# Will this change to a Trainium2 kernel pass its check?

The kernel runs 3 model parts in a row (ast, sdxl, stablelm) on the 8 cores of one Trainium2 chip. It is written with Tile and Bass and kept as a source tree under src/, which a build step joins into one file. The check builds it, runs it in the instruction-level simulator with the race detector on, and compares the outputs with a reference. The source before the change passes.

## The change

~~~diff
--- a/src/common/heads.py
+++ b/src/common/heads.py
@@ -30,14 +30,4 @@
         return view[..., bass.ds(at, self.whole)]
     def middle(self, view):
         return view[..., self.whole : self.whole + HEAD]
-def turn_values(env, vt, slots, cuts):
-    rows = vt.shape[0]
-    turned = env.arena.psum("one", [PART, len(cuts), rows], BF16)
-    for b, (at, size) in enumerate(cuts):
-        env.nc.tensor.transpose(turned[:size, b, :], vt[:, at : at + size], env.tile("ident")[:rows, :rows])
-    whole = sum(size == cuts[0][1] for _, size in cuts)
-    for parts, part in ((cuts[0][1], slice(0, whole)), (cuts[-1][1], slice(whole, len(cuts)))):
-        if part.start < part.stop:
-            src = turned[:parts, part, :].rearrange("p b (n e) -> p b n e", e=HEAD)
-            env.nc.vector.tensor_copy(env.tile("v")[:parts, part, slots, :HEAD], src)
 
--- a/src/common/matmul.py
+++ b/src/common/matmul.py
@@ -1,21 +1,5 @@
-from src.common.shapes import F32, PART
 def accumulate(env, out, pairs):
     last = len(pairs) - 1
     for i, (lhs, rhs) in enumerate(pairs):
         env.nc.tensor.matmul(out, lhsT=lhs, rhs=rhs, start=i == 0, stop=i == last)
-class Wide:
-    def __init__(self, env, rows, count, size):
-        assert count <= 2 and size <= 512
-        self.env, self.rows, self.count, self.size = env, rows, count, size
-        self.tile = env.arena.psum("wide", [PART, 2, 512], F32)
-    def fill(self, lhs, rhs, depth):
-        for i in range(self.count):
-            accumulate(self.env, self.piece(i), [(lhs(k), rhs(k, i)) for k in range(depth)])
-        return self
-    def piece(self, i, rows=None):
-        return self.tile[rows or slice(0, self.rows), i, : self.size]
-    def part(self, rows=None):
-        return self.tile[rows or slice(0, self.rows), : self.count, : self.size]
-    def split(self, ap):
-        return ap.rearrange("p (i s) -> p i s", s=self.size)
 
--- a/src/common/project.py
+++ /dev/null
@@ -1,5 +0,0 @@
-from src.common.matmul import Wide
-from src.common.shapes import SHARD
-def weights_first(env, weight, cols, depth, moving, pieces=2, size=4 * SHARD):
-    return Wide(env, cols.stop - cols.start, pieces, size).fill(lambda k: weight[:, k, cols], moving, depth)
-
--- a/src/common/softmax.py
+++ b/src/common/softmax.py
@@ -1,33 +1,21 @@
-from src.common.matmul import Wide
-from src.common.shapes import ACT, ALU, AXIS, F32, HEAD, PART
-def masked(env, psum, lhs, rhs, at, mask):
-    size = mask.shape[1]
-    env.nc.tensor.matmul(psum, lhsT=lhs, rhs=rhs, start=True, stop=False)
-    env.nc.tensor.matmul(psum[:, at : at + size], lhsT=env.tile("ident")[:size, :size], rhs=mask, start=False, stop=True)
-def negated_max(env, out, scores, axis=AXIS.XY):
-    env.nc.vector.tensor_reduce(out=out, in_=scores, axis=axis, op=ALU.max, negate=True)
-def to_row(env, columns, out):
-    row, at = env.arena.psum("one", [PART, 512], F32), 0
-    for column in columns:
-        size = column.shape[0]
-        env.nc.tensor.matmul(row[:1, at : at + size], lhsT=column, rhs=env.tile("ident")[:size, :size], start=True, stop=True)
-        at += size
-    env.nc.vector.tensor_copy(out, row[:1, :at])
+from src.common.shapes import ACT, ALU, AXIS
+def negated_max(env, out, scores):
+    env.nc.vector.tensor_reduce(out=out, in_=scores, axis=AXIS.X, op=ALU.max, negate=True)
 def exponential(env, out, scores):
     env.nc.scalar.activation(out, scores, ACT.Exp)
-def mix(env, out, rinv, blocks):
-    n = out.shape[1] if len(out.shape) == 2 else out.shape[1] * out.shape[2]
-    sums = env.arena.psum("one", [PART, 512], F32)
-    for b, (values, weights, first) in enumerate(blocks):
-        env.nc.tensor.matmul(sums[:, first:n], lhsT=values, rhs=weights, start=b == 0, stop=b == len(blocks) - 1)
-    inverse = rinv[:, :n]
-    env.nc.scalar.activation(inverse, sums[HEAD:, :n], ACT.Ln)
-    env.nc.scalar.activation(inverse, inverse, ACT.Exp, scale=-1.0)
-    shape = (lambda ap: ap) if len(out.shape) == 2 else (lambda ap: ap.rearrange("p (s t) -> p s t", t=out.shape[2]))
-    env.nc.vector.tensor_tensor(out=out, in0=shape(sums[:HEAD, :n]), in1=shape(inverse), op=ALU.mult)
-def wide_scores(env, rows, lhs, rhs, pieces, size):
-    scores = Wide(env, rows, pieces, size)
-    for i in range(pieces):
-        env.nc.tensor.matmul(scores.piece(i), lhsT=lhs(i), rhs=rhs(i), start=True, stop=True)
-    return scores
+def find_max(s, out, scores, axis, made):
+    return s.do("dve", s.env.nc.vector.tensor_reduce, out=out, in_=scores, axis=axis, op=ALU.max, negate=True, needs=(made,))
+def turn_maxima(s, banks, bank, columns, out, found):
+    ident, row, at = s.env.tile("ident"), banks.flat(bank)[:1, :], 0
+    for i, column in enumerate(columns):
+        size = column.shape[0]
+        turned = s.matmul(row[:, at : at + size], column, ident[:size, :size], needs=(found, *banks.needs(bank)), mark=i == len(columns) - 1)
+        at += size
+    token = s.do("dve", s.env.nc.vector.tensor_copy, out, row[:, :at], needs=(turned,))
+    banks.release(bank, 1, token)
+    return token
+def log_of_sums(s, out, sums, *needs):
+    return s.do("act", s.env.nc.scalar.activation, out, sums, ACT.Ln, needs=needs)
+def inverse_from_log(s, out, log):
+    return s.do("act", s.env.nc.scalar.activation, out, out, ACT.Exp, scale=-1.0, needs=(log,))
 
--- a/src/common/units.py
+++ b/src/common/units.py
@@ -1,6 +1,7 @@
 from src.common.arena import Buffer
 from src.common.heads import HALF, UNIT
 from src.common.shapes import ACT, ALU, AXIS, BF16, F32, HEAD, PART, TOKENS
+from src.common.softmax import find_max, inverse_from_log, log_of_sums, turn_maxima
 BUFS = 2
 BLOCKS, CUTS = TOKENS // PART, UNIT // PART
 def buffers(first, last):
@@ -28,17 +29,12 @@
         needs = (*u.ready_q, *u.ready_k, *self.banks.needs(bank, 2))
         for h in (0, 1):
             made = s.matmul(out[:, h, :], q, k[:, h * half : (h + 1) * half], needs=needs, mark=h == 1)
-        least = self.work("neg", i)[:, b : b + 1]
-        self.least = s.do("dve", self.env.nc.vector.tensor_reduce, out=least, in_=out, axis=AXIS.XY, op=ALU.max, negate=True, needs=(made,))
+        self.least = find_max(s, self.work("neg", i)[:, b : b + 1], out, AXIS.XY, made)
         self.banks.release(bank, 2, self.least)
     def turn(self, i):
-        s, env, bank = self.s, self.env, 7
-        neg, row = self.work("neg", i), self.banks.flat(bank)[:1, :UNIT]
-        needs = (self.least, *self.banks.needs(bank))
-        for b in range(CUTS):
-            turned = s.matmul(row[:, b * PART : (b + 1) * PART], neg[:, b : b + 1], env.tile("ident")[:], needs=needs, mark=b == CUTS - 1)
-        self.row[i] = s.do("dve", env.nc.vector.tensor_copy, env.tile("q")[HEAD : HEAD + 1, self.units[i].unit, :], row, needs=(turned,))
-        self.banks.release(bank, 1, self.row[i])
+        columns = [self.work("neg", i)[:, b : b + 1] for b in range(CUTS)]
+        row = self.env.tile("q")[HEAD : HEAD + 1, self.units[i].unit, :]
+        self.row[i] = turn_maxima(self.s, self.banks, 7, columns, row, self.least)
     def weigh(self, i, j):
         s, u, bank = self.s, self.units[i], 4
         out, k = self.banks.view(bank, 2)[:, :, :UNIT], self.env.tile("k")[:, u.slot, :]
@@ -55,11 +51,10 @@
         needs = (self.weighed[i, j], *u.ready_v, *(self.banks.needs(bank) if j == 0 else ()))
         self.summed[i] = s.accumulate(out, pairs, needs, j == 0, 2 * j + 2 == BLOCKS, 2 * j + 2 == BLOCKS)
     def log(self, i):
-        sums, needs = self.banks.flat(6)[HEAD:, :UNIT], (self.summed[i], self.mixed.get(i - BUFS))
-        self.logs = self.s.do("act", self.env.nc.scalar.activation, self.work("rinv", i)[:], sums, ACT.Ln, needs=needs)
+        sums = self.banks.flat(6)[HEAD:, :UNIT]
+        self.logs = log_of_sums(self.s, self.work("rinv", i)[:], sums, self.summed[i], self.mixed.get(i - BUFS))
     def invert(self, i):
-        rinv = self.work("rinv", i)[:]
-        self.inverse = self.s.do("act", self.env.nc.scalar.activation, rinv, rinv, ACT.Exp, scale=-1.0, needs=(self.logs,))
+        self.inverse = inverse_from_log(self.s, self.work("rinv", i)[:], self.logs)
     def divide(self, i):
         s, by_core, bank = self.s, "p (s t) -> p s t", 6
         sums, inverse = (ap.rearrange(by_core, t=HALF) for ap in (self.banks.flat(bank)[:HEAD, :UNIT], self.work("rinv", i)[:]))
--- a/src/sdxl/cross.py
+++ b/src/sdxl/cross.py
@@ -1,7 +1,7 @@
 from src.common import rows as output
 from src.common.follow import Follow
 from src.common.matmul import accumulate
-from src.common.shapes import ALU, AXIS, BF16, F32, HEAD, PART, SHARD
+from src.common.shapes import ALU, BF16, F32, HEAD, PART, SHARD
 from src.common.heads import HIGH, LOW, SCALE
 from src.common.softmax import exponential, negated_max
 from src.sdxl import config as cfg, mlp
@@ -31,7 +31,7 @@
         scores = env.arena.psum("one", [PART, per, cfg.MEM], F32)
         for j, n in enumerate(some):
             env.nc.tensor.matmul(scores[:SHARD, j, :], lhsT=q[:HEAD, n % 2, n // 2, :], rhs=key(env, n)[:HEAD], start=True, stop=True)
-        negated_max(env, neg[:, some[0] : some[-1] + 1], scores[:SHARD, : len(some), :], AXIS.X)
+        negated_max(env, neg[:, some[0] : some[-1] + 1], scores[:SHARD, : len(some), :])
 def rows(env, half):
     q, neg, here = env.tile("s.cq"), env.tile("s.cneg"), slice(half * PER, (half + 1) * PER)
     for o, copy in ((0, env.nc.vector.tensor_copy), (1, env.nc.scalar.copy)):
--- a/src/stablelm/causal.py
+++ b/src/stablelm/causal.py
@@ -1,4 +1,5 @@
-from src.common.shapes import ACT, ALU, AXIS, HEAD, PART
+from src.common.shapes import ACT, ALU, AXIS, HEAD
+from src.common.softmax import find_max, inverse_from_log, log_of_sums, turn_maxima
 from src.stablelm import config as cfg
 from src.stablelm.plan import ROWS
 N = cfg.TOKENS
@@ -19,19 +20,14 @@
         out = self.banks.flat(bank)[:size, : at + size]
         q, k = self.env.tile("q")[:, i, at : at + size], self.env.tile("k")[:, i, : at + size]
         made = self.masked(out, q, k, at, 0, (self.ready["q", i], self.ready["k", i], *self.banks.needs(bank)))
-        neg = self.least_of(i, b)[:size]
-        self.least[i] = s.do("dve", self.env.nc.vector.tensor_reduce, out=neg, in_=out, axis=AXIS.X, op=ALU.max, negate=True, needs=(made,))
+        self.least[i] = find_max(s, self.least_of(i, b)[:size], out, AXIS.X, made)
         self.banks.release(bank, 1, self.least[i])
     def least_of(self, i, b):
         column = i % 2 * len(ROWS) + b
         return self.env.tile(f"neg{i // 2}")[:, column : column + 1]
     def turn(self, i):
-        s, bank = self.s, 1
-        row, needs = self.banks.flat(bank)[:1, :N], (self.least[i], *self.banks.needs(bank))
-        for b, (at, size) in enumerate(ROWS):
-            turned = s.matmul(row[:, at : at + size], self.least_of(i, b)[:size], self.ident[:size, :size], needs=needs, mark=b == len(ROWS) - 1)
-        self.row[i] = s.do("dve", self.env.nc.vector.tensor_copy, self.env.tile("q")[HEAD : HEAD + 1, i, :N], row, needs=(turned,))
-        self.banks.release(bank, 1, self.row[i])
+        columns = [self.least_of(i, b)[:size] for b, (_, size) in enumerate(ROWS)]
+        self.row[i] = turn_maxima(self.s, self.banks, 1, columns, self.env.tile("q")[HEAD : HEAD + 1, i, :N], self.least[i])
     def place(self, i, b):
         first = 2 + i % 2 * 2
         return (first, 0) if b == 0 else (first + 1, (b - 1) * LATE)
@@ -56,8 +52,7 @@
             self.summed[i] = s.matmul(self.banks.flat(bank)[:, at:N], self.env.tile("v")[:size, b, i, :], weights[:size, b, at:N], b == 0, last, needs, last)
     def divide(self, i):
         s, nc, rinv, sums = self.s, self.env.nc, self.work("rinv", i)[:, :N], self.banks.flat(6 + i % 2)
-        log = s.do("act", nc.scalar.activation, rinv, sums[HEAD:, :N], ACT.Ln, needs=(self.summed[i], self.mixed.get(i - 2)))
-        inverse = s.do("act", nc.scalar.activation, rinv, rinv, ACT.Exp, scale=-1.0, needs=(log,))
+        inverse = inverse_from_log(s, rinv, log_of_sums(s, rinv, sums[HEAD:, :N], self.summed[i], self.mixed.get(i - 2)))
         self.mixed[i] = s.do("dve", nc.vector.tensor_tensor, out=self.outs[i], in0=sums[:HEAD, :N], in1=rinv, op=ALU.mult, needs=(inverse,))
         self.banks.release(6 + i % 2, 1, self.mixed[i], inverse)
     def scores(self, i):
~~~

## Review

The diff deletes turn_values, Wide, weights_first, masked, to_row, mix and wide_scores and moves the reduce, turn and log steps into src/common/softmax.py. Does any line of src/ still name a deleted function, or a softmax import that the change drops?

~~~text
$ grep -rnE 'turn_values|Wide|weights_first|masked|to_row|mix\(|wide_scores|negated_max|common\.softmax|common\.matmul|common\.project|import softmax|import matmul|import project' src
src/sdxl/cross.py:3:from src.common.matmul import accumulate
src/sdxl/cross.py:6:from src.common.softmax import exponential, negated_max
src/sdxl/cross.py:34:        negated_max(env, neg[:, some[0] : some[-1] + 1], scores[:SHARD, : len(some), :], AXIS.X)
src/sdxl/cross.py:51:def mix(env, half):
src/sdxl/cross.py:76:    mix(env, 0)
src/sdxl/cross.py:79:    mix(env, 1)
src/sdxl/memory.py:1:from src.common.matmul import accumulate
src/common/project.py:1:from src.common.matmul import Wide
src/common/project.py:3:def weights_first(env, weight, cols, depth, moving, pieces=2, size=4 * SHARD):
src/common/project.py:4:    return Wide(env, cols.stop - cols.start, pieces, size).fill(lambda k: weight[:, k, cols], moving, depth)
src/common/matmul.py:6:class Wide:
src/common/softmax.py:1:from src.common.matmul import Wide
src/common/softmax.py:3:def masked(env, psum, lhs, rhs, at, mask):
src/common/softmax.py:7:def negated_max(env, out, scores, axis=AXIS.XY):
src/common/softmax.py:9:def to_row(env, columns, out):
src/common/softmax.py:18:def mix(env, out, rinv, blocks):
src/common/softmax.py:28:def wide_scores(env, rows, lhs, rhs, pieces, size):
src/common/softmax.py:29:    scores = Wide(env, rows, pieces, size)
src/common/heads.py:33:def turn_values(env, vt, slots, cuts):
src/stablelm/causal.py:13:    def masked(self, out, lhs, rhs, at, kind, needs):
src/stablelm/causal.py:21:        made = self.masked(out, q, k, at, 0, (self.ready["q", i], self.ready["k", i], *self.banks.needs(bank)))
src/stablelm/causal.py:44:            made.append(self.masked(outs[b], self.env.tile("k")[:, i, at : at + size], self.env.tile("q")[:, i, at:N], 0, 1, needs))
~~~

The grep lists the deleted functions used only by each other; the masked in causal.py is its own method, and cross.py keeps accumulate, exponential and negated_max. Hazards in the diff: bank release or needs in turn_maxima, shape or size differences, lost PART and AXIS imports. What do the callers in src/stablelm/causal.py, seen in the diff, hold for size, bank and order?

~~~text
$ cat -n src/stablelm/causal.py | sed -n '1,80p'
1	from src.common.shapes import ACT, ALU, AXIS, HEAD, PART
2	from src.stablelm import config as cfg
3	from src.stablelm.plan import ROWS
4	N = cfg.TOKENS
5	LATE = 256
6	class Heads:
7	    def __init__(self, s, banks, ready, outs):
8	        self.s, self.env, self.banks, self.ready, self.outs = s, s.env, banks, ready, outs
9	        self.mask, self.ident = s.env.tile("l.mask"), s.env.tile("ident")
10	        self.least, self.row, self.weighed, self.summed, self.mixed = {}, {}, {}, {}, {}
11	    def work(self, name, i):
12	        return self.env.tile(f"{name}{i % 2}")
13	    def masked(self, out, lhs, rhs, at, kind, needs):
14	        size = out.shape[0]
15	        self.s.matmul(out, lhs, rhs, True, False, needs)
16	        return self.s.matmul(out[:, at : at + size], self.ident[:size, :size], self.mask[:size, kind, :size], False, True, mark=True)
17	    def score(self, i, b):
18	        s, (at, size), bank = self.s, ROWS[b], b % 2 if i < 2 else 0
19	        out = self.banks.flat(bank)[:size, : at + size]
20	        q, k = self.env.tile("q")[:, i, at : at + size], self.env.tile("k")[:, i, : at + size]
21	        made = self.masked(out, q, k, at, 0, (self.ready["q", i], self.ready["k", i], *self.banks.needs(bank)))
22	        neg = self.least_of(i, b)[:size]
23	        self.least[i] = s.do("dve", self.env.nc.vector.tensor_reduce, out=neg, in_=out, axis=AXIS.X, op=ALU.max, negate=True, needs=(made,))
24	        self.banks.release(bank, 1, self.least[i])
25	    def least_of(self, i, b):
26	        column = i % 2 * len(ROWS) + b
27	        return self.env.tile(f"neg{i // 2}")[:, column : column + 1]
28	    def turn(self, i):
29	        s, bank = self.s, 1
30	        row, needs = self.banks.flat(bank)[:1, :N], (self.least[i], *self.banks.needs(bank))
31	        for b, (at, size) in enumerate(ROWS):
32	            turned = s.matmul(row[:, at : at + size], self.least_of(i, b)[:size], self.ident[:size, :size], needs=needs, mark=b == len(ROWS) - 1)
33	        self.row[i] = s.do("dve", self.env.nc.vector.tensor_copy, self.env.tile("q")[HEAD : HEAD + 1, i, :N], row, needs=(turned,))
34	        self.banks.release(bank, 1, self.row[i])
35	    def place(self, i, b):
36	        first = 2 + i % 2 * 2
37	        return (first, 0) if b == 0 else (first + 1, (b - 1) * LATE)
38	    def weigh(self, i):
39	        s, weights, outs, made = self.s, self.work("weights", i), [], []
40	        for b, (at, size) in enumerate(ROWS):
41	            bank, column = self.place(i, b)
42	            outs.append(self.banks.flat(bank)[:size, column : column + N - at])
43	            needs = (self.row[i], *(self.banks.needs(bank) if column == 0 else ()))
44	            made.append(self.masked(outs[b], self.env.tile("k")[:, i, at : at + size], self.env.tile("q")[:, i, at:N], 0, 1, needs))
45	        for b, (at, size) in enumerate(ROWS):
46	            needs = (made[0] if b == 0 else made[-1], self.summed.get(i - 2))
47	            token = s.do("act", self.env.nc.scalar.activation, weights[:size, b, at:N], outs[b], ACT.Exp, needs=needs)
48	            self.weighed[i, b] = token
49	        for b in range(len(ROWS)):
50	            self.banks.release(self.place(i, b)[0], 1, token)
51	    def sum(self, i):
52	        s, weights, bank = self.s, self.work("weights", i), 6 + i % 2
53	        for b, (at, size) in enumerate(ROWS):
54	            needs = (self.weighed[i, b], self.ready["v", i // 2], *(self.banks.needs(bank) if b == 0 else ()))
55	            last = b == len(ROWS) - 1
56	            self.summed[i] = s.matmul(self.banks.flat(bank)[:, at:N], self.env.tile("v")[:size, b, i, :], weights[:size, b, at:N], b == 0, last, needs, last)
57	    def divide(self, i):
58	        s, nc, rinv, sums = self.s, self.env.nc, self.work("rinv", i)[:, :N], self.banks.flat(6 + i % 2)
59	        log = s.do("act", nc.scalar.activation, rinv, sums[HEAD:, :N], ACT.Ln, needs=(self.summed[i], self.mixed.get(i - 2)))
60	        inverse = s.do("act", nc.scalar.activation, rinv, rinv, ACT.Exp, scale=-1.0, needs=(log,))
61	        self.mixed[i] = s.do("dve", nc.vector.tensor_tensor, out=self.outs[i], in0=sums[:HEAD, :N], in1=rinv, op=ALU.mult, needs=(inverse,))
62	        self.banks.release(6 + i % 2, 1, self.mixed[i], inverse)
63	    def scores(self, i):
64	        for b in range(len(ROWS)):
65	            self.score(i, b)
66	    def run(self):
67	        assert len(self.outs) == 4
68	        self.turn(0)
69	        self.weigh(0)
70	        self.score(2, 0)
71	        self.turn(1)
72	        self.score(2, 1)
73	        self.weigh(1)
74	        self.score(2, 2)
75	        self.sum(0)
76	        self.turn(2)
77	        self.score(3, 0)
78	        self.divide(0)
79	        self.weigh(2)
80	        self.score(3, 1)
~~~

Lines 28-34 of src/stablelm/causal.py compute the bank needs once before three or more matmuls; turn_maxima calls banks.needs inside the loop, so a stateful needs would differ. Where are needs, release, flat, do, matmul and the new function names defined, and who else calls needs or release?

~~~text
$ grep -rnE 'def (needs|release|flat|view|do|matmul|accumulate|find_max|turn_maxima|log_of_sums|inverse_from_log|exponential)\b|find_max|turn_maxima|log_of_sums|inverse_from_log|banks\.(needs|release)' src
src/sdxl/attention.py:30:        banks.release(4, 2, keys[1])
src/sdxl/attention.py:31:        banks.release(6, 2, queries[3])
src/sdxl/attention.py:32:        banks.release(2, 2, keys[2], queries[4])
src/common/products.py:17:                    needs = (*ready(k), *(banks.needs(job.bank + i) if begin else ()))
src/common/norm.py:33:            token = self.s.matmul(out, normed[:, k * PART : (k + 1) * PART], ident[: self.rows, : self.rows], needs=(*needs, *self.banks.needs(banks[i % 2])), mark=last)
src/common/norm.py:46:            self.banks.release(bank, 1, token)
src/common/section.py:51:    def do(self, engine, call, *args, needs=(), **kwargs):
src/common/section.py:57:    def matmul(self, out, lhs, rhs, start=True, stop=True, needs=(), mark=False):
src/common/section.py:62:    def accumulate(self, out, pairs, needs=(), start=True, stop=True, mark=True):
src/common/units.py:28:        needs = (*u.ready_q, *u.ready_k, *self.banks.needs(bank, 2))
src/common/units.py:33:        self.banks.release(bank, 2, self.least)
src/common/units.py:37:        needs = (self.least, *self.banks.needs(bank))
src/common/units.py:41:        self.banks.release(bank, 1, self.row[i])
src/common/units.py:47:            made = s.matmul(out[:, n, :], k[:, at : at + PART], self.env.tile("q")[:, u.unit, :], needs=(self.row[i], *self.banks.needs(bank, 2)), mark=n == 1)
src/common/units.py:50:        self.banks.release(bank, 2, token)
src/common/units.py:55:        needs = (self.weighed[i, j], *u.ready_v, *(self.banks.needs(bank) if j == 0 else ()))
src/common/units.py:68:        self.banks.release(bank, 1, self.mixed[i], self.inverse)
src/common/banks.py:8:    def view(self, bank, count=1):
src/common/banks.py:13:    def flat(self, bank):
src/common/banks.py:15:    def needs(self, bank, count=1):
src/common/banks.py:17:    def release(self, bank, count, *tokens):
src/common/mlp.py:14:            self.banks.release(bank, 2, token)
src/common/mlp.py:22:            self.banks.release(bank, 2, token)
src/common/mlp.py:40:            banks.release(bank, 2, token)
src/common/matmul.py:2:def accumulate(env, out, pairs):
src/common/softmax.py:16:def exponential(env, out, scores):
src/common/qkv.py:22:    banks.release(bank, 2, flat)
src/common/qkv.py:30:            turned = s.matmul(out[:, b, :], vt[:rows, at : at + PART], env.tile("ident")[:rows, :rows], needs=(flat, *banks.needs(spare)), mark=b == half - 1)
src/common/qkv.py:33:        banks.release(spare, 1, tokens[-1])
src/ast/attention.py:40:            banks.release(0, 1, turned)
src/ast/attention.py:45:        banks.release(4, 2, *keys)
src/ast/attention.py:46:        banks.release(6, 2, *queries)
src/build.py:175:    def needs(a, b, seen):  # whether loading a needs b loaded first
src/stablelm/causal.py:21:        made = self.masked(out, q, k, at, 0, (self.ready["q", i], self.ready["k", i], *self.banks.needs(bank)))
src/stablelm/causal.py:24:        self.banks.release(bank, 1, self.least[i])
src/stablelm/causal.py:30:        row, needs = self.banks.flat(bank)[:1, :N], (self.least[i], *self.banks.needs(bank))
src/stablelm/causal.py:34:        self.banks.release(bank, 1, self.row[i])
src/stablelm/causal.py:43:            needs = (self.row[i], *(self.banks.needs(bank) if column == 0 else ()))
src/stablelm/causal.py:50:            self.banks.release(self.place(i, b)[0], 1, token)
src/stablelm/causal.py:54:            needs = (self.weighed[i, b], self.ready["v", i // 2], *(self.banks.needs(bank) if b == 0 else ()))
(45 lines in all)
~~~

The grep places needs, flat, view and release in src/common/banks.py lines 8-17 and none of its printed lines, 40 of 45, names find_max, turn_maxima, log_of_sums or inverse_from_log. Does needs at line 15 consume its stored tokens when called?

~~~text
$ cat -n src/common/banks.py | sed -n '1,25p'
1	from src.common.shapes import F32, PART
2	TILES = ((0, 2), (2, 2), (4, 2), (6, 2))
3	COLUMNS = 512
4	class Banks:
5	    def __init__(self, env):
6	        self.tiles = [(first, count, env.arena.banks(first, [PART, count, COLUMNS], F32)) for first, count in TILES]
7	        self.free = [()] * 8
8	    def view(self, bank, count=1):
9	        for first, n, tile in self.tiles:
10	            if first <= bank and bank + count <= first + n:
11	                return tile[:, bank - first : bank - first + count, :]
12	        raise AssertionError((bank, count))
13	    def flat(self, bank):
14	        return self.view(bank)[:, 0, :]
15	    def needs(self, bank, count=1):
16	        return [token for i in range(bank, bank + count) for token in self.free[i]]
17	    def release(self, bank, count, *tokens):
18	        for i in range(bank, bank + count):
19	            self.free[i] = tokens
~~~

The same grep places do, matmul and accumulate in src/common/section.py lines 51-62. How does do turn its needs into waits, does it accept None and repeated tokens, and do those waits depend on the calling line?

~~~text
$ cat -n src/common/section.py | sed -n '1,75p'
1	ENGINES = ("pe", "act", "dve", "pool")
2	class Token:
3	    def __init__(self, engine, value):
4	        self.engine, self.value = engine, value
5	class Semaphores:
6	    def __init__(self, env, sets=2):
7	        self.sets = [{e: env.tc.alloc_semaphore(f"section{i}_{e}") for e in ENGINES} for i in range(sets)]
8	        self.turn = 0
9	    def take(self):
10	        self.turn += 1
11	        return self.sets[self.turn % len(self.sets)]
12	class Section:
13	    def __init__(self, env, name):
14	        self.env, self.name, self.sems = env, name, env.semaphores.take()
15	        nc = env.nc
16	        self.queues = {"pe": nc.tensor, "act": nc.scalar, "dve": nc.vector, "pool": nc.gpsimd}
17	        self.count, self.seen, self.tiles = dict.fromkeys(ENGINES, 0), {}, {}
18	        self.last = {e: {} for e in ENGINES}
19	        self.open = {e: set() for e in ENGINES}
20	    def __enter__(self):
21	        self.done = {}
22	        self.body = self.env.tc.tile_critical(name=self.name, done=self.done)
23	        self.body.__enter__()
24	        return self
25	    def __exit__(self, *error):
26	        assert error[0] or not any(self.open.values()), f"{self.name}: the last matmul does not count"
27	        for engine in ENGINES:
28	            for name, value in self.last[engine].items():
29	                self.done.setdefault((self.sems[engine], value), []).append(self.tiles[name][:])
30	            if self.count[engine]:
31	                self.done.setdefault((self.sems[engine], self.count[engine]), [])
32	        return self.body.__exit__(*error)
33	    def need(self, engine, *tokens):
34	        for token in tokens:
35	            if token is not None and self.seen.get((engine, token.engine), 0) < token.value:
36	                self.queues[engine].wait_ge(self.sems[token.engine], token.value)
37	                self.seen[engine, token.engine] = token.value
38	    def touch(self, engine, aps):
39	        for ap in aps:
40	            name = getattr(getattr(ap, "tensor", None), "name", None)
41	            if name in self.env.arena.by_tensor:
42	                self.tiles[name] = self.env.arena.by_tensor[name]
43	                self.open[engine].add(name)
44	    def mark(self, engine, instruction):
45	        instruction.then_inc(self.sems[engine], 1)
46	        self.count[engine] += 1
47	        for name in self.open[engine]:
48	            self.last[engine][name] = self.count[engine]
49	        self.open[engine].clear()
50	        return Token(engine, self.count[engine])
51	    def do(self, engine, call, *args, needs=(), **kwargs):
52	        if engine == "pool" and self.count[engine]:
53	            needs = (*needs, Token(engine, self.count[engine]))
54	        self.need(engine, *needs)
55	        self.touch(engine, (*args, *kwargs.values()))
56	        return self.mark(engine, call(*args, **kwargs))
57	    def matmul(self, out, lhs, rhs, start=True, stop=True, needs=(), mark=False):
58	        self.need("pe", *needs)
59	        self.touch("pe", (out, lhs, rhs))
60	        instruction = self.env.nc.tensor.matmul(out, lhsT=lhs, rhs=rhs, start=start, stop=stop)
61	        return self.mark("pe", instruction) if mark else None
62	    def accumulate(self, out, pairs, needs=(), start=True, stop=True, mark=True):
63	        last, token = len(pairs) - 1, None
64	        for i, (lhs, rhs) in enumerate(pairs):
65	            token = self.matmul(out, lhs, rhs, start and i == 0, stop and i == last, needs if i == 0 else (), mark and i == last)
66	        return token
67	    def warm(self, out, count, needs=()):
68	        zeros = self.env.tile("zeros")
69	        for i in range(count):
70	            self.matmul(out, zeros[:, : out.shape[0]], zeros[:, : out.shape[1]], needs=needs, mark=i == count - 1)
~~~

banks.py lines 15-16 only build a list from self.free, so repeated needs return equal tokens until release; section.py lines 33-37 skip None and tokens already seen. In src/common/units.py, do work and the neg and row slices give the same tiles when called once per column, and are PART and the other imports still used?

~~~text
$ cat -n src/common/units.py | sed -n '1,80p'
1	from src.common.arena import Buffer
2	from src.common.heads import HALF, UNIT
3	from src.common.shapes import ACT, ALU, AXIS, BF16, F32, HEAD, PART, TOKENS
4	BUFS = 2
5	BLOCKS, CUTS = TOKENS // PART, UNIT // PART
6	def buffers(first, last):
7	    return [
8	        b
9	        for i in range(BUFS)
10	        for b in (
11	            Buffer(f"weights{i}", [PART, BLOCKS, UNIT], BF16, first, last),
12	            Buffer(f"rinv{i}", [HEAD, UNIT], F32, first, last),
13	            Buffer(f"neg{i}", [PART, 8], BF16, first, last),
14	        )
15	    ]
16	class Unit:
17	    def __init__(self, unit, slot, out, ready_q, ready_k):
18	        self.unit, self.slot, self.out, self.ready_q, self.ready_k, self.ready_v = unit, slot, out, ready_q, ready_k, ()
19	class Attention:
20	    def __init__(self, s, banks, units):
21	        self.s, self.env, self.banks, self.units = s, s.env, banks, units
22	        self.row, self.weighed, self.summed, self.mixed = {}, {}, {}, {}
23	    def work(self, name, i):
24	        return self.env.tile(f"{name}{i % BUFS}")
25	    def score(self, i, b):
26	        s, u, half, bank = self.s, self.units[i], TOKENS // 2, (CUTS * i + b) % 2 * 2
27	        q, k, out = self.env.tile("q")[:, u.unit, b * PART : (b + 1) * PART], self.env.tile("k")[:, u.slot, :], self.banks.view(bank, 2)[:, :, :half]
28	        needs = (*u.ready_q, *u.ready_k, *self.banks.needs(bank, 2))
29	        for h in (0, 1):
30	            made = s.matmul(out[:, h, :], q, k[:, h * half : (h + 1) * half], needs=needs, mark=h == 1)
31	        least = self.work("neg", i)[:, b : b + 1]
32	        self.least = s.do("dve", self.env.nc.vector.tensor_reduce, out=least, in_=out, axis=AXIS.XY, op=ALU.max, negate=True, needs=(made,))
33	        self.banks.release(bank, 2, self.least)
34	    def turn(self, i):
35	        s, env, bank = self.s, self.env, 7
36	        neg, row = self.work("neg", i), self.banks.flat(bank)[:1, :UNIT]
37	        needs = (self.least, *self.banks.needs(bank))
38	        for b in range(CUTS):
39	            turned = s.matmul(row[:, b * PART : (b + 1) * PART], neg[:, b : b + 1], env.tile("ident")[:], needs=needs, mark=b == CUTS - 1)
40	        self.row[i] = s.do("dve", env.nc.vector.tensor_copy, env.tile("q")[HEAD : HEAD + 1, self.units[i].unit, :], row, needs=(turned,))
41	        self.banks.release(bank, 1, self.row[i])
42	    def weigh(self, i, j):
43	        s, u, bank = self.s, self.units[i], 4
44	        out, k = self.banks.view(bank, 2)[:, :, :UNIT], self.env.tile("k")[:, u.slot, :]
45	        for n in (0, 1):
46	            at = (2 * j + n) * PART
47	            made = s.matmul(out[:, n, :], k[:, at : at + PART], self.env.tile("q")[:, u.unit, :], needs=(self.row[i], *self.banks.needs(bank, 2)), mark=n == 1)
48	        token = s.do("act", self.env.nc.scalar.activation, self.work("weights", i)[:, 2 * j : 2 * j + 2, :], out, ACT.Exp, needs=(made, self.summed.get(i - BUFS)))
49	        self.weighed[i, j] = token
50	        self.banks.release(bank, 2, token)
51	    def sum(self, i, j):
52	        s, u, bank = self.s, self.units[i], 6
53	        out, v, weights = self.banks.flat(bank)[:, :UNIT], self.env.tile("v"), self.work("weights", i)
54	        pairs = [(v[:, b, u.slot, :], weights[:, b, :]) for b in (2 * j, 2 * j + 1)]
55	        needs = (self.weighed[i, j], *u.ready_v, *(self.banks.needs(bank) if j == 0 else ()))
56	        self.summed[i] = s.accumulate(out, pairs, needs, j == 0, 2 * j + 2 == BLOCKS, 2 * j + 2 == BLOCKS)
57	    def log(self, i):
58	        sums, needs = self.banks.flat(6)[HEAD:, :UNIT], (self.summed[i], self.mixed.get(i - BUFS))
59	        self.logs = self.s.do("act", self.env.nc.scalar.activation, self.work("rinv", i)[:], sums, ACT.Ln, needs=needs)
60	    def invert(self, i):
61	        rinv = self.work("rinv", i)[:]
62	        self.inverse = self.s.do("act", self.env.nc.scalar.activation, rinv, rinv, ACT.Exp, scale=-1.0, needs=(self.logs,))
63	    def divide(self, i):
64	        s, by_core, bank = self.s, "p (s t) -> p s t", 6
65	        sums, inverse = (ap.rearrange(by_core, t=HALF) for ap in (self.banks.flat(bank)[:HEAD, :UNIT], self.work("rinv", i)[:]))
66	        out = self.units[i].out
67	        self.mixed[i] = s.do("dve", self.env.nc.vector.tensor_tensor, out=out[:], in0=sums, in1=inverse, op=ALU.mult, needs=(self.inverse,))
68	        self.banks.release(bank, 1, self.mixed[i], self.inverse)
69	    def ahead(self, i, *blocks):
70	        if i < len(self.units):
71	            for b in blocks:
72	                self.score(i, b)
73	    def run(self, late):
74	        n = len(self.units)
75	        self.turn(0)
76	        self.ahead(1, 0, 1)
77	        for i in range(n):
78	            self.weigh(i, 0)
79	            self.ahead(i + 1, 2)
80	            if i == 0:
~~~

section.py line 39 onward finds tiles by name through env.arena, and causal.py line 27 calls env.tile by name. Where is tile defined, where are neg, rinv, ident and q declared, and does any importing line name project, causal or units as a module?

~~~text
$ grep -rnE 'def tile\(|by_tensor|"ident"|"neg|"rinv|f"neg|Buffer\("q"|\bproject\b|import .*(causal|units|softmax|matmul|heads)' src
src/main.py:6:from src.common import consts, heads, mlp, units
src/sdxl/cross.py:41:            env.nc.tensor.matmul(row[:1, j, :], lhsT=neg[:, n : n + 1], rhs=env.tile("ident")[:SHARD, :SHARD], start=True, stop=True)
src/sdxl/cross.py:67:        nc.tensor.transpose(turned[:, j, :], flat[:, at : at + PART], env.tile("ident")[:SHARD, :SHARD])
src/sdxl/cross.py:83:    output.project(env, "s_cross_out", env.tile("s.x")[:], early, late, env.tile("s.bco")[:], mlp.follow(env, cols), warm=(0, cfg.WARM_NORM))
src/sdxl/memory.py:10:            nc.tensor.transpose(turned[:, j, :], raw[:, (first + j) * PART : (first + j + 1) * PART], env.tile("ident")[:])
src/sdxl/memory.py:26:            nc.tensor.transpose(turned[:, j, :], flat[:, (first + j) * PART : (first + j + 1) * PART], env.tile("ident")[:])
src/sdxl/attention.py:1:from src.common import heads, products, qkv, rows
src/sdxl/attention.py:60:    rows.project(env, "s_out", env.tile("s.x")[:], early, late, env.tile("s.bo")[:], cross.follow(env, cols), warm=(cfg.WARM_OUT, cfg.WARM_NORM), go=True)
src/common/norm.py:28:        ident, places, tokens = self.env.tile("ident"), {}, [None, None]
src/common/section.py:41:            if name in self.env.arena.by_tensor:
src/common/section.py:42:                self.tiles[name] = self.env.arena.by_tensor[name]
src/common/units.py:12:            Buffer(f"rinv{i}", [HEAD, UNIT], F32, first, last),
src/common/units.py:13:            Buffer(f"neg{i}", [PART, 8], BF16, first, last),
src/common/units.py:31:        least = self.work("neg", i)[:, b : b + 1]
src/common/units.py:36:        neg, row = self.work("neg", i), self.banks.flat(bank)[:1, :UNIT]
src/common/units.py:39:            turned = s.matmul(row[:, b * PART : (b + 1) * PART], neg[:, b : b + 1], env.tile("ident")[:], needs=needs, mark=b == CUTS - 1)
src/common/units.py:59:        self.logs = self.s.do("act", self.env.nc.scalar.activation, self.work("rinv", i)[:], sums, ACT.Ln, needs=needs)
src/common/units.py:61:        rinv = self.work("rinv", i)[:]
src/common/units.py:65:        sums, inverse = (ap.rearrange(by_core, t=HALF) for ap in (self.banks.flat(bank)[:HEAD, :UNIT], self.work("rinv", i)[:]))
src/common/arena.py:46:        self.by_tensor, self.turn = {}, dict.fromkeys(GROUPS, 0)
src/common/arena.py:50:        self.by_tensor[tile[:].tensor.name] = tile
src/common/arena.py:52:    def tile(self, name):
src/common/shares.py:46:                        pairs = [(tile[:, start : min(start + PART, tile.shape[1])], env.tile("ident")[:]) for start in starts]
src/common/stream.py:13:        tiles = {view.tensor.name: self.env.arena.by_tensor[view.tensor.name] for view, _ in loads}
src/common/rows.py:4:def project(env, name, x, early, late, bias, follow, warm, go=False):
src/common/consts.py:8:        Buffer("ident", [PART, PART], BF16, first, last),
src/common/consts.py:17:    raw, ident = env.tile("ident_raw"), env.tile("ident")
src/common/columns.py:26:        nc.tensor.transpose(turned[:], env.tile(f"{self.tag}.rows")[: self.count, :], env.tile("ident")[: self.count, : self.count])
src/common/columns.py:31:        turned = s.matmul(out[:, : self.count], rows, env.tile("ident")[: self.count, : self.count], mark=True)
src/common/env.py:10:    def tile(self, name):
src/common/softmax.py:6:    env.nc.tensor.matmul(psum[:, at : at + size], lhsT=env.tile("ident")[:size, :size], rhs=mask, start=False, stop=True)
src/common/softmax.py:13:        env.nc.tensor.matmul(row[:1, at : at + size], lhsT=column, rhs=env.tile("ident")[:size, :size], start=True, stop=True)
src/common/qkv.py:30:            turned = s.matmul(out[:, b, :], vt[:rows, at : at + PART], env.tile("ident")[:rows, :rows], needs=(flat, *banks.needs(spare)), mark=b == half - 1)
src/common/heads.py:12:        Buffer("q", [PART, UNITS, UNIT], BF16, first, last),
src/common/heads.py:37:        env.nc.tensor.transpose(turned[:size, b, :], vt[:, at : at + size], env.tile("ident")[:rows, :rows])
src/ast/attention.py:2:from src.common import heads, products, qkv, rows
src/ast/attention.py:63:    rows.project(env, f"a{i}_out", env.tile("a.x")[:], early, late, env.tile("a.bo")[:, i, :], mlp.follow(env, i, cols), warm=(cfg.WARM_OUT, cfg.WARM_NORM))
src/stablelm/causal.py:9:        self.mask, self.ident = s.env.tile("l.mask"), s.env.tile("ident")
src/stablelm/causal.py:27:        return self.env.tile(f"neg{i // 2}")[:, column : column + 1]
src/stablelm/causal.py:58:        s, nc, rinv, sums = self.s, self.env.nc, self.work("rinv", i)[:, :N], self.banks.flat(6 + i % 2)
(43 lines in all)
~~~

The earlier grep showed src/build.py line 175 ordering modules by what they load. The change adds imports of src.common.softmax to units.py and causal.py and makes project.py disappear. Does the join rely on import cycles, unique names or an empty-module rule that these edits could break?

~~~text
$ cat -n src/build.py | sed -n '130,209p'
130	                self.visit(x, [*scopes, frozenset(bound(n.body))], top)
131	        elif isinstance(n, COMPS):
132	            self.visit(n.generators[0].iter, scopes, top)
133	            mine = {x.id for g in n.generators for x in ast.walk(g.target) if isinstance(x, ast.Name)}
134	            inner = [s for s in scopes if not isinstance(s, frozenset)] + [mine]
135	            for x in ast.iter_child_nodes(n):
136	                if x is n.generators[0]:
137	                    for y in (x.target, *x.ifs):
138	                        self.visit(y, inner, top)
139	                else:
140	                    self.visit(x, inner, top)
141	        else:
142	            for x in ast.iter_child_nodes(n):
143	                self.visit(x, scopes, top)
144	
145	    def joined(self):
146	        lines = [x.encode() for x in self.text.rstrip("\n").split("\n")]
147	        for line, col, old, new in sorted(set(self.edits), reverse=True):
148	            end = old if isinstance(old, int) else col + len(old.encode())
149	            lines[line - 1] = lines[line - 1][:col] + new.encode() + lines[line - 1][end:]
150	        for n in self.drop:
151	            lines[n.lineno - 1 : n.end_lineno] = [b""] * (n.end_lineno - n.lineno + 1)
152	        return [x.decode() for x in lines]
153	
154	
155	LOADED = {}
156	
157	
158	def load(name):
159	    if name not in LOADED:
160	        if not path_of(name).exists():
161	            sys.exit(f"no such module: {name}")
162	        LOADED[name] = Module(name)
163	        for m in LOADED[name].imports:
164	            load(m)
165	    return LOADED[name]
166	
167	
168	def main():
169	    load("src.main")
170	    for m in LOADED.values():
171	        for n in m.tree.body:
172	            if n not in m.drop:
173	                m.visit(n, [], True)
174	
175	    def needs(a, b, seen):  # whether loading a needs b loaded first
176	        seen.add(a)
177	        return any(x == b or (x not in seen and needs(x, b, seen)) for x in LOADED[a].strong - {a})
178	
179	    order, begun = [], set()
180	
181	    def place(name):
182	        begun.add(name)
183	        m = LOADED[name]
184	        for x in (*m.imports, *sorted(m.strong)):
185	            if x not in begun and (x in m.strong or not any(needs(x, y, set()) for y in begun - set(order))):
186	                place(x)
187	        order.append(name)
188	
189	    for name in ["src.main", *LOADED]:
190	        if name not in begun:
191	            place(name)
192	    out, where = ['"""Built by src/build.py from the modules under src/: edit those."""', "from __future__ import annotations"], []
193	    for name in order:
194	        out.append(f"# ---- {name}")
195	        where.append((len(out), name.replace(".", "/") + ".py"))
196	        out += LOADED[name].joined()
197	    target = Path(sys.argv[1]) if len(sys.argv) > 1 else SRC.parent / f"tile_{NAME}.py"
198	    text = "\n".join(out) + "\n"
199	    compile(text, str(target), "exec")
200	    target.write_text(text)
201	    Path("lines_" + target.name + ".json").write_text(json.dumps(where))
202	    print(f"{target.name}: {len(order)} modules, {len(out)} lines")
203	
204	
205	if __name__ == "__main__":
206	    main()
~~~

units.py lines 23-24 and 34-41 show work as a plain name lookup with CUTS columns of PART rows in neg; build.py joins only loaded modules. The new turn adds up sizes where causal.py lines 31-32 took each at from ROWS. What are ROWS, TOKENS of stablelm, UNIT and PART, so that the sums match?

~~~text
$ grep -rnE '^(ROWS|TOKENS|UNIT|UNITS|PART|HEAD|HALF|SHARD|CORES|ACT|ALU|AXIS|BATCH)\b.*=|^[A-Z_, ]+ = |ROWS' src
src/main.py:22:SBUF_BYTES = 212_800
src/sdxl/cross.py:8:PER = 5
src/sdxl/config.py:2:WIDTH = 1280
src/sdxl/config.py:3:NEXT_WIDTH = 2048
src/sdxl/config.py:4:COLS = WIDTH // PART
src/sdxl/config.py:5:MEM = 128
src/sdxl/config.py:6:MEM_COLS = 2048 // PART
src/sdxl/config.py:7:WHOLE = 2
src/sdxl/config.py:8:MINE = (WHOLE + 1) * HEAD
src/sdxl/config.py:9:HIDDEN = 5120 // CORES // PART
src/sdxl/config.py:10:WARM, WARM_UP, WARM_OUT, WARM_NORM, WARM_SUM = 3, 11, 6, 8, 8
src/sdxl/config.py:11:GATHER_WAVES = 5
src/sdxl/config.py:12:EPS = "eps5"
src/sdxl/config.py:13:PAIR, ALL = ("core_a", "core_b"), ("core_a", "core_b", "hbm")
src/sdxl/config.py:14:SHARDING = {
src/sdxl/plan.py:6:COLUMNS = 6 * cfg.COLS + 2 * cfg.HIDDEN
src/sdxl/plan.py:7:WAVES = (4, 3, 2, 1)
src/sdxl/memory.py:4:EACH = cfg.WIDTH // CORES
src/sdxl/attention.py:11:UNIT_SLOTS = (0, 0, 1, 1, 2)
src/sdxl/weights.py:6:BY_BLOCK = "(k p) c -> p k c"
src/schedule.py:1:STAGES = (
src/schedule.py:7:FIRST, LAST = STAGES[0], STAGES[-1]
src/common/products.py:4:PIECE = GROUP * SHARD
src/common/norm.py:2:STAT = 6
src/common/norm.py:3:MEAN, VAR, RSTD = 48, 49, 50
src/common/norm.py:4:WORK = 64
src/common/section.py:1:ENGINES = ("pe", "act", "dve", "pool")
src/common/units.py:4:BUFS = 2
src/common/units.py:5:BLOCKS, CUTS = TOKENS // PART, UNIT // PART
src/common/arena.py:2:ALIGN = 64
src/common/arena.py:63:BANK_BYTES = 2048
src/common/arena.py:64:GROUPS = {"wide": (0, 2), "one": (4, 5, 6, 7)}
src/common/shares.py:5:PER_BANK = 4
src/common/banks.py:2:TILES = ((0, 2), (2, 2), (4, 2), (6, 2))
src/common/banks.py:3:COLUMNS = 512
src/common/stream.py:1:RING = 8
src/common/mlp.py:4:PAIRS = (0, 2, 4, 6)
src/common/mlp.py:42:SOFTMAX_TABLE = "natural_log_exp_and_others"
src/common/consts.py:4:EPS = {"eps5": 1e-5, "eps6": 1e-6}
src/common/consts.py:5:NEVER = -1e30
(123 lines in all)
~~~

build.py lines 145-202 rewrite names and join modules in load order. turn_maxima and log_of_sums bring parameters and locals named columns, banks, s and a starred needs. Do the binding and import rules above line 130 treat such names as local and refuse nothing in the new modules?

~~~text
$ cat -n src/build.py | sed -n '20,99p'
20	    return SRC.parent / (module.replace(".", "/") + ".py")
21	
22	
23	def bound(nodes):
24	    """Names that these statements bind in their own scope."""
25	    out, todo = set(), list(nodes)
26	    while todo:
27	        n = todo.pop()
28	        if isinstance(n, (ast.FunctionDef, ast.AsyncFunctionDef, ast.ClassDef)):
29	            out.add(n.name)
30	        elif isinstance(n, (ast.Import, ast.ImportFrom)):
31	            out |= {(a.asname or a.name).split(".")[0] for a in n.names}
32	        elif isinstance(n, COMPS):
33	            todo += [x for x in ast.walk(n) if isinstance(x, ast.NamedExpr)]
34	        elif not isinstance(n, ast.Lambda):
35	            if isinstance(n, ast.Name) and not isinstance(n.ctx, ast.Load):
36	                out.add(n.id)
37	            if isinstance(n, (ast.ExceptHandler, ast.MatchAs, ast.MatchStar)) and n.name:
38	                out.add(n.name)
39	            todo += ast.iter_child_nodes(n)
40	    return out
41	
42	
43	class Module:
44	    def __init__(self, name):
45	        self.name, self.text = name, path_of(name).read_text()
46	        self.tree = ast.parse(self.text, str(path_of(name)))
47	        self.prefix = "" if name == "src.main" else name.removeprefix("src.").replace(".", "_") + "__"
48	        self.names, self.modules, self.drop, self.edits, self.strong, self.futures = {}, {}, [], [], set(), []
49	        for n in ast.walk(self.tree):
50	            ours = isinstance(n, ast.ImportFrom) and (n.level or (n.module or "").split(".")[0] == "src")
51	            ours = ours or isinstance(n, ast.Import) and any(a.name.split(".")[0] == "src" for a in n.names)
52	            if ours and (n not in self.tree.body or getattr(n, "level", 0)):
53	                sys.exit(f"{path_of(name)}:{n.lineno}: import src modules at the top of the file, by full path")
54	            if ours:
55	                self.drop.append(n)
56	                for a in n.names:
57	                    if isinstance(n, ast.Import):
58	                        if not a.asname:
59	                            sys.exit(f"{path_of(name)}:{n.lineno}: write 'import {a.name} as x'")
60	                        self.modules[a.asname] = a.name
61	                    elif path_of(f"{n.module}.{a.name}").exists():
62	                        self.modules[a.asname or a.name] = f"{n.module}.{a.name}"
63	                    else:
64	                        self.names[a.asname or a.name] = (n.module, a.name, n.lineno)
65	            elif isinstance(n, ast.ImportFrom) and n.module == "__future__":
66	                self.drop.append(n)
67	        self.own = bound(n for n in self.tree.body if n not in self.drop)
68	        self.imports = list(dict.fromkeys([m for m, _, _ in self.names.values()] + list(self.modules.values())))
69	
70	    def resolve(self, name, at):
71	        if name in self.own:
72	            return self.name, self.prefix + name
73	        if name not in self.names:
74	            sys.exit(f"{at}: {self.name} has no name {name}")
75	        module, there, line = self.names[name]
76	        return load(module).resolve(there, f"{path_of(self.name)}:{line}")
77	
78	    def edit(self, line, col, old, new):
79	        if new != old:
80	            self.edits.append((line, col, old, new))
81	
82	    def visit(self, n, scopes, top):
83	        """scopes: the local names of the enclosing functions; top: whether n runs when the module is loaded."""
84	        local = lambda name: any(name in s for s in scopes)
85	        at = f"{path_of(self.name)}:{getattr(n, 'lineno', 0)}"
86	        if isinstance(n, ast.Attribute) and isinstance(n.value, ast.Name) and n.value.id in self.modules and not local(n.value.id):
87	            assert isinstance(n.ctx, ast.Load) and n.lineno == n.end_lineno, f"{at}: not supported"
88	            home, new = load(self.modules[n.value.id]).resolve(n.attr, at)
89	            self.edits.append((n.lineno, n.col_offset, n.end_col_offset, new))
90	            top and self.strong.add(home)
91	            return
92	        if isinstance(n, ast.Name):
93	            if not local(n.id) and (n.id in self.own or n.id in self.names):
94	                home, new = self.resolve(n.id, at)
95	                self.edit(n.lineno, n.col_offset, n.id, new)
96	                top and self.strong.add(home)
97	            return
98	        if isinstance(n, (ast.Import, ast.ImportFrom)):
99	            if not scopes and self.prefix:
~~~

The grep places the tile lookups in src/common/arena.py line 52 and src/common/env.py line 10, and the deleted Wide used an arena.psum group named wide. Is tile a pure lookup of an already placed tile?

~~~text
$ cat -n src/common/arena.py | sed -n '1,75p'
1	from src.common.shapes import F32
2	ALIGN = 64
3	class Buffer:
4	    def __init__(self, name, shape, dtype, first, last):
5	        self.name, self.shape, self.dtype = name, shape, dtype
6	        self.first, self.last = first, last
7	        size = 4 if dtype == F32 else 2
8	        for n in shape[1:]:
9	            size *= n
10	        self.bytes = -(-size // ALIGN) * ALIGN
11	        self.offset = None
12	def place(buffers, stages):
13	    number = {s: i for i, s in enumerate(stages)}
14	    spans = {b.name: (number[b.first], number[b.last]) for b in buffers}
15	    length = {name: hi - lo for name, (lo, hi) in spans.items()}
16	    orders = (
17	        lambda b: (-length[b.name], -b.bytes),
18	        lambda b: (-b.bytes, -length[b.name]),
19	        lambda b: -b.bytes * (length[b.name] + 1),
20	        lambda b: (length[b.name] < len(stages) // 2, -b.bytes),
21	        lambda b: (length[b.name] < len(stages) // 2, spans[b.name][0], -b.bytes),
22	        lambda b: (length[b.name] < len(stages) // 4, -b.bytes, spans[b.name][0]),
23	    )
24	    key = min(orders, key=lambda key: fit(sorted(buffers, key=key), spans))
25	    return fit(sorted(buffers, key=key), spans)
26	def fit(ordered, spans):
27	    done, top = [], 0
28	    for b in ordered:
29	        lo, hi = spans[b.name]
30	        busy = sorted((o.offset, o.offset + o.bytes) for o in done if spans[o.name][0] <= hi and lo <= spans[o.name][1])
31	        at = 0
32	        for start, end in busy:
33	            if at + b.bytes <= start:
34	                break
35	            at = max(at, end)
36	        b.offset = at
37	        done.append(b)
38	        top = max(top, at + b.bytes)
39	    return top
40	class Arena:
41	    def __init__(self, tc, stack, buffers, stages, limit):
42	        used = place(buffers, stages)
43	        assert used <= limit, f"SBUF plan takes {used} of {limit} bytes per partition"
44	        self.used, self.buffers, self.live = used, {b.name: b for b in buffers}, {}
45	        assert len(self.buffers) == len(buffers)
46	        self.by_tensor, self.turn = {}, dict.fromkeys(GROUPS, 0)
47	        self.pool = stack.enter_context(tc.sbuf_pool(name="arena", bufs=1))
48	        self.psum_pool = stack.enter_context(tc.psum_pool(name="banks", bufs=1))
49	    def known(self, tile):
50	        self.by_tensor[tile[:].tensor.name] = tile
51	        return tile
52	    def tile(self, name):
53	        if name not in self.live:
54	            b = self.buffers[name]
55	            self.live[name] = self.known(self.pool.tile(b.shape, b.dtype, name=name.replace(".", "_"), offset=b.offset))
56	        return self.live[name]
57	    def banks(self, first, shape, dtype=F32):
58	        return self.known(self.psum_pool.tile(shape, dtype, name=f"bank{first}", offset=first * BANK_BYTES))
59	    def psum(self, group, shape, dtype=F32):
60	        firsts = GROUPS[group]
61	        self.turn[group] += 1
62	        return self.banks(firsts[self.turn[group] % len(firsts)], shape, dtype)
63	BANK_BYTES = 2048
64	GROUPS = {"wide": (0, 2), "one": (4, 5, 6, 7)}
~~~

arena.py lines 52-56 create a tile once and return it afterwards; build.py drops no locals. The list of constants was cut short and showed neither ROWS nor UNIT values. What values have ROWS, stablelm TOKENS, UNIT and PART, and do lines with self, banks or outs in causal.py still use PART?

~~~text
$ grep -rnE '\bROWS\b|^[A-Z_, ]*\b(PART|UNIT|TOKENS|SHARD)\b[A-Z_, ]* = |^ .*(self|Heads|outs|banks)\b.*\bPART\b' src
src/sdxl/attention.py:44:                *qkv.turn_value(s, banks, 6, PART, slice(0, 2), flats[3], vts[0]),
src/sdxl/weights.py:34:            self.add(name, (env.ins[f"sdxl_{name}"].rearrange("(k p) -> k p", p=PART), 0))
src/common/norm.py:33:            token = self.s.matmul(out, normed[:, k * PART : (k + 1) * PART], ident[: self.rows, : self.rows], needs=(*needs, *self.banks.needs(banks[i % 2])), mark=last)
src/common/units.py:27:        q, k, out = self.env.tile("q")[:, u.unit, b * PART : (b + 1) * PART], self.env.tile("k")[:, u.slot, :], self.banks.view(bank, 2)[:, :, :half]
src/common/banks.py:6:        self.tiles = [(first, count, env.arena.banks(first, [PART, count, COLUMNS], F32)) for first, count in TILES]
src/common/mlp.py:12:            token = self.s.do("act", self.env.nc.scalar.activation, self.block(m), pair(self.banks, bank, slice(0, PART)), ACT.Gelu_apprx_tanh, bias=bias, needs=(made,))
src/common/mlp.py:20:            token = self.s.do("dve", nc.vector.scalar_tensor_tensor, out=here, in0=pair(self.banks, bank, slice(0, PART)), scalar=bias, in1=here, op0=ALU.add, op1=ALU.mult, needs=needs)
src/common/mlp.py:37:            src = pair(banks, bank, slice(0, PART)).rearrange("p i (s t) -> p i s t", t=SHARD)
src/common/mlp.py:41:        products.run(s, banks, moving, [Job(weight, slice(c * PART, (c + 1) * PART), bank, done)], [range(depth)], lambda k: hidden.ready[k])
src/common/columns.py:33:    def col(self, name, index=0, parts=slice(0, PART)):
src/common/matmul.py:10:        self.tile = env.arena.psum("wide", [PART, 2, 512], F32)
src/common/shapes.py:3:PART = 128
src/common/shapes.py:4:TOKENS = 768
src/common/shapes.py:5:SHARD = TOKENS // CORES
src/common/follow.py:17:        blocks = self.normed.shape[1] // PART
src/common/follow.py:23:                    applied[j] = self.apply(waves[j][0] * PART, (waves[j][-1] + 1) * PART)
src/common/heads.py:6:UNIT = CORES * HALF
src/ast/attention.py:48:        flat = qkv.flat_value(s, banks, 2, PART, made[2], vt, cols.col("b_v", i))
src/ast/attention.py:51:        work.run(lambda: qkv.turn_value(s, banks, 6, PART, slice(0, 2), flat, vt))
src/ast/weights.py:30:            self.first.add(name, (self.env.ins[f"ast_{name}"].rearrange("l (k p) -> (l k) p", p=PART), 0))
src/ast/weights.py:39:            self.rest.add(name, (env.ins[f"ast_{name}"].rearrange("l (k p) -> (l k) p", p=PART), 0))
src/ast/weights.py:40:        self.rest.add("b_up", (env.ins["ast_b_up"].rearrange("l (k p) -> (l k) p", p=PART), 0))
src/ast/weights.py:43:    def col(self, name, index=0, parts=slice(0, PART)):
src/stablelm/config.py:4:TOKENS = 320
src/stablelm/causal.py:3:from src.stablelm.plan import ROWS
src/stablelm/causal.py:18:        s, (at, size), bank = self.s, ROWS[b], b % 2 if i < 2 else 0
src/stablelm/causal.py:26:        column = i % 2 * len(ROWS) + b
src/stablelm/causal.py:31:        for b, (at, size) in enumerate(ROWS):
src/stablelm/causal.py:32:            turned = s.matmul(row[:, at : at + size], self.least_of(i, b)[:size], self.ident[:size, :size], needs=needs, mark=b == len(ROWS) - 1)
src/stablelm/causal.py:40:        for b, (at, size) in enumerate(ROWS):
src/stablelm/causal.py:45:        for b, (at, size) in enumerate(ROWS):
src/stablelm/causal.py:49:        for b in range(len(ROWS)):
src/stablelm/causal.py:53:        for b, (at, size) in enumerate(ROWS):
src/stablelm/causal.py:55:            last = b == len(ROWS) - 1
src/stablelm/causal.py:64:        for b in range(len(ROWS)):
src/stablelm/project.py:4:from src.stablelm.plan import ROWS
src/stablelm/project.py:51:        vt, out = env.tile(f"vt{j}")[:, :n], self.banks.flat(bank)[:, : len(ROWS) * PART].rearrange("p (b c) -> p b c", c=PART)
src/stablelm/project.py:54:            for b, (at, size) in enumerate(ROWS):
src/stablelm/project.py:55:                turned = s.matmul(out[:size, b, :], vt[:, at : at + size], env.tile("ident")[:], needs=(flat,), mark=b == len(ROWS) - 1)
src/stablelm/plan.py:6:ROWS = blocks(cfg.TOKENS, PART)
(50 lines in all)
~~~

The last grep showed PART 128, TOKENS 320 for stablelm and ROWS as blocks(cfg.TOKENS, PART), but neither the body of blocks nor the value of HALF; no printed line shows another use of PART in causal.py. Left open: the exact starts in ROWS, and causal.py past line 80. Does the changed kernel pass the check?

## Verdict

1. The change deletes helpers and moves four repeated steps of units.py and causal.py into softmax.py. In the grep over src/, the deleted names in softmax.py, project.py, heads.py and matmul.py have no outside user; causal.py line 13 has its own masked.
2. Waits: before, turn computed the bank needs once (units.py 37, causal.py 30); turn_maxima computes them per matmul. banks.py 15-16 only reads self.free, release comes after the copy, and section.py 33-37 skips tokens already seen, so the same waits are issued. Closed.
3. Order and counts: matmuls, mark on the last one, DVE copy with the turned token, then release of bank 7 or 1 are as before. Ln still needs summed and mixed; None is skipped at section.py 35. Exp still needs the Ln token. Closed.
4. Memory: arena.py 52-56 returns the same tile on each lookup, so work and least_of are safe to call per column. Closed.
5. Values: both find_max calls pass their old axis; cross.py 34 passed AXIS.X, now fixed inside. Columns now start at summed sizes. For units this equals b * PART. For causal it needs contiguous ROWS; blocks(320, 128) was not opened, likely 0, 128, 256. This risk weighs most, and likely comes out equal.
6. Build: softmax.py imports shapes alone, so no load cycle arises. PART dropped from causal.py is unused in lines 6-80; beyond 80 it is likely unused. The kernel likely passes.

Forecast: passes.

## The check

~~~text
tile_stack_ast_sdxl_stablelm.py: 46 modules, 1810 lines
Relative error of output 0 in the simulator: 3.863e-03
Relative error of output 1 in the simulator: 4.690e-03
Relative error of output 2 in the simulator: 4.702e-03
1 passed
~~~

## What the pass rests on

The kernel passed with outputs 0 to 2 within 4.8e-03. The safety question is whether found in turn_maxima is a wait that nothing else covers; units.py turns on bank 7 while its scores use banks 0 to 3. In src/sdxl/attention.py, which tokens free bank 7 and when do the scores of unit 0 precede turn?

~~~text
$ cat -n src/sdxl/attention.py | sed -n '10,61p'
10	from src.sdxl import config as cfg, cross
11	UNIT_SLOTS = (0, 0, 1, 1, 2)
12	def follow(env, cols, before):
13	    columns, (x, y) = Gathered(env, "s.1", cfg.COLS, cfg.GATHER_WAVES), before
14	    return FollowRounded(env, x, y, env.tile("s.n1")[:], "work0", cfg.EPS, columns.mine, columns.size, lambda k: cols.col("g_a", k), lambda k: cols.col("b_a", k))
15	def gather(env):
16	    Gathered(env, "s.1", cfg.COLS, cfg.GATHER_WAVES).send()
17	def attend(env):
18	    source, weight = Gathered(env, "s.1", cfg.COLS, cfg.GATHER_WAVES), env.tile("s.wqkv")
19	    outs = [env.tile(f"s.mu{u}") for u in range(len(UNIT_SLOTS))]
20	    with Section(env, "s_attention") as s:
21	        banks = Banks(env)
22	        s.warm(banks.flat(3), cfg.WARM)
23	        made = {}
24	        def job(j, bank):
25	            return Job(weight, slice(j * PART, (j + 1) * PART), bank, lambda token: made.update({j: token}))
26	        products.run(s, banks, source.group, [job(0, 4), job(1, 6), job(2, 2)], source.rounds(), begun=env.stream.signal)
27	        keys = [qkv.key(s, banks, bank, part, slot, made[j]) for slot, (j, bank, part) in enumerate(((0, 4, LOW), (0, 4, HIGH), (2, 2, LOW)))]
28	        places = ((1, 6, LOW, 0), (1, 6, LOW, 1), (1, 6, HIGH, 0), (1, 6, HIGH, 1), (2, 2, HIGH, None))
29	        queries = [qkv.query(s, banks, bank, part, unit, half, made[j]) for unit, (j, bank, part, half) in enumerate(places)]
30	        banks.release(4, 2, keys[1])
31	        banks.release(6, 2, queries[3])
32	        banks.release(2, 2, keys[2], queries[4])
33	        work = Attention(s, banks, [Unit(u, slot, outs[u], (queries[u],), (keys[slot],)) for u, slot in enumerate(UNIT_SLOTS)])
34	        beside = iter([lambda b=b: work.ahead(0, b) for b in range(3)])
35	        vts, flats = [env.tile(f"vt{j}") for j in (0, 1)], {}
36	        def late_job(j, bank, rows, vt):
37	            def done(token):
38	                flats[j] = qkv.flat_value(s, banks, bank, rows, token, vt)
39	            return Job(weight, slice(j * PART, j * PART + rows), bank, done)
40	        jobs = [late_job(4, 6, HEAD, vts[1]), late_job(3, 4, PART, vts[0])]
41	        products.run(s, banks, source.group, jobs, [range(cfg.COLS)], beside=beside)
42	        work.run(
43	            lambda: [
44	                *qkv.turn_value(s, banks, 6, PART, slice(0, 2), flats[3], vts[0]),
45	                *qkv.turn_value(s, banks, 6, HEAD, slice(2, 3), flats[4], vts[1]),
46	            ]
47	        )
48	def send(env):
49	    outs = [env.tile(f"s.mu{u}") for u in range(len(UNIT_SLOTS))]
50	    whole, middle = env.tile("s.mf"), env.tile("s.ms")
51	    places = [(whole[part, :, half, :], outs[2 * i + half][:]) for i, part in enumerate((LOW, HIGH)) for half in (0, 1)]
52	    env.exchange.swap([places, [(middle[:], outs[4][:])]])
53	def out(env, cols):
54	    heads.clear_maxima(env)
55	    whole = env.tile("s.mf")[:].rearrange("e r h t -> e r (h t)")
56	    middle = env.tile("s.ms")[:].rearrange("e (j h) t -> e j (h t)", h=2)
57	    wof, wos = env.tile("s.wof"), env.tile("s.wos")
58	    early = [(whole[:, r, :], wof[:, r, :]) for r in range(CORES)]
59	    late = [(middle[:, j, :], wos[:, j, :]) for j in range(CORES // 2)]
60	    rows.project(env, "s_out", env.tile("s.x")[:], early, late, env.tile("s.bo")[:], cross.follow(env, cols), warm=(cfg.WARM_OUT, cfg.WARM_NORM), go=True)
~~~

units.py line 75 calls turn(0) first in run, and the rest of run was not printed beyond line 80. For the later units, which calls stand on the tensor engine between the last score of a unit and its turn, and could their waits cover found?

~~~text
$ cat -n src/common/units.py | sed -n '20,95p'
20	class Attention:
21	    def __init__(self, s, banks, units):
22	        self.s, self.env, self.banks, self.units = s, s.env, banks, units
23	        self.row, self.weighed, self.summed, self.mixed = {}, {}, {}, {}
24	    def work(self, name, i):
25	        return self.env.tile(f"{name}{i % BUFS}")
26	    def score(self, i, b):
27	        s, u, half, bank = self.s, self.units[i], TOKENS // 2, (CUTS * i + b) % 2 * 2
28	        q, k, out = self.env.tile("q")[:, u.unit, b * PART : (b + 1) * PART], self.env.tile("k")[:, u.slot, :], self.banks.view(bank, 2)[:, :, :half]
29	        needs = (*u.ready_q, *u.ready_k, *self.banks.needs(bank, 2))
30	        for h in (0, 1):
31	            made = s.matmul(out[:, h, :], q, k[:, h * half : (h + 1) * half], needs=needs, mark=h == 1)
32	        self.least = find_max(s, self.work("neg", i)[:, b : b + 1], out, AXIS.XY, made)
33	        self.banks.release(bank, 2, self.least)
34	    def turn(self, i):
35	        columns = [self.work("neg", i)[:, b : b + 1] for b in range(CUTS)]
36	        row = self.env.tile("q")[HEAD : HEAD + 1, self.units[i].unit, :]
37	        self.row[i] = turn_maxima(self.s, self.banks, 7, columns, row, self.least)
38	    def weigh(self, i, j):
39	        s, u, bank = self.s, self.units[i], 4
40	        out, k = self.banks.view(bank, 2)[:, :, :UNIT], self.env.tile("k")[:, u.slot, :]
41	        for n in (0, 1):
42	            at = (2 * j + n) * PART
43	            made = s.matmul(out[:, n, :], k[:, at : at + PART], self.env.tile("q")[:, u.unit, :], needs=(self.row[i], *self.banks.needs(bank, 2)), mark=n == 1)
44	        token = s.do("act", self.env.nc.scalar.activation, self.work("weights", i)[:, 2 * j : 2 * j + 2, :], out, ACT.Exp, needs=(made, self.summed.get(i - BUFS)))
45	        self.weighed[i, j] = token
46	        self.banks.release(bank, 2, token)
47	    def sum(self, i, j):
48	        s, u, bank = self.s, self.units[i], 6
49	        out, v, weights = self.banks.flat(bank)[:, :UNIT], self.env.tile("v"), self.work("weights", i)
50	        pairs = [(v[:, b, u.slot, :], weights[:, b, :]) for b in (2 * j, 2 * j + 1)]
51	        needs = (self.weighed[i, j], *u.ready_v, *(self.banks.needs(bank) if j == 0 else ()))
52	        self.summed[i] = s.accumulate(out, pairs, needs, j == 0, 2 * j + 2 == BLOCKS, 2 * j + 2 == BLOCKS)
53	    def log(self, i):
54	        sums = self.banks.flat(6)[HEAD:, :UNIT]
55	        self.logs = log_of_sums(self.s, self.work("rinv", i)[:], sums, self.summed[i], self.mixed.get(i - BUFS))
56	    def invert(self, i):
57	        self.inverse = inverse_from_log(self.s, self.work("rinv", i)[:], self.logs)
58	    def divide(self, i):
59	        s, by_core, bank = self.s, "p (s t) -> p s t", 6
60	        sums, inverse = (ap.rearrange(by_core, t=HALF) for ap in (self.banks.flat(bank)[:HEAD, :UNIT], self.work("rinv", i)[:]))
61	        out = self.units[i].out
62	        self.mixed[i] = s.do("dve", self.env.nc.vector.tensor_tensor, out=out[:], in0=sums, in1=inverse, op=ALU.mult, needs=(self.inverse,))
63	        self.banks.release(bank, 1, self.mixed[i], self.inverse)
64	    def ahead(self, i, *blocks):
65	        if i < len(self.units):
66	            for b in blocks:
67	                self.score(i, b)
68	    def run(self, late):
69	        n = len(self.units)
70	        self.turn(0)
71	        self.ahead(1, 0, 1)
72	        for i in range(n):
73	            self.weigh(i, 0)
74	            self.ahead(i + 1, 2)
75	            if i == 0:
76	                ready = late()
77	                for unit in self.units:
78	                    unit.ready_v = ready
79	            else:
80	                self.sum(i - 1, 2)
81	                self.log(i - 1)
82	            self.weigh(i, 1)
83	            if i + 1 < n:
84	                self.turn(i + 1)
85	            self.ahead(i + 2, 0)
86	            if i:
87	                self.invert(i - 1)
88	                self.divide(i - 1)
89	            self.weigh(i, 2)
90	            self.ahead(i + 2, 1)
91	            self.sum(i, 0)
92	            self.sum(i, 1)
93	        self.sum(n - 1, 2)
94	        self.log(n - 1)
95	        self.invert(n - 1)
~~~

attention.py line 44 calls qkv.turn_value with banks 6 and line 33 of qkv.py releases a spare bank with its last token, so that token likely frees bank 6 rather than bank 7; its engine is not shown so far. Which engine makes the tokens of turn_value, and which spare bank does it use?

~~~text
$ cat -n src/common/qkv.py | sed -n '1,60p'
1	from src.common.gathered import GROUP
2	from src.common.heads import HALF, SCALE
3	from src.common.products import pair, wide
4	from src.common.shapes import ACT, ALU, HEAD, PART, SHARD, TOKENS
5	def key(s, banks, bank, rows, slot, made, bias=None):
6	    out = wide(s.env.tile("k")[:HEAD, slot, :])
7	    return evacuate(s, out, pair(banks, bank, rows), bias, made)
8	def evacuate(s, out, src, bias, *needs):
9	    if bias is None:
10	        return s.do("act", s.env.nc.scalar.copy, out, src, needs=needs)
11	    return s.do("act", s.env.nc.scalar.activation, out, src, ACT.Identity, bias=bias, needs=needs)
12	def query(s, banks, bank, rows, unit, half, made, bias=None):
13	    env = s.env
14	    out = env.tile("q")[:HEAD, unit, :].rearrange("p (g r t) -> p g r t", r=GROUP, t=HALF)
15	    src = pair(banks, bank, rows).rearrange("p g (r t) -> p g r t", t=SHARD)
16	    src = env.columns(src, env.odd * HALF, HALF) if half is None else src[..., half * HALF : (half + 1) * HALF]
17	    if bias is None:
18	        return s.do("dve", env.nc.vector.tensor_scalar_mul, out, src, SCALE, needs=(made,))
19	    return s.do("dve", env.nc.vector.tensor_scalar, out=out, in0=src, scalar1=bias, scalar2=SCALE, op0=ALU.add, op1=ALU.mult, needs=(made,))
20	def flat_value(s, banks, bank, rows, made, vt, bias=None):
21	    flat = evacuate(s, wide(vt[:rows, :]), pair(banks, bank, slice(0, rows)), bias, made)
22	    banks.release(bank, 2, flat)
23	    return flat
24	def turn_value(s, banks, spare, rows, slots, flat, vt):
25	    env, half, tokens = s.env, TOKENS // PART // 2, []
26	    out = banks.flat(spare)[:, : half * rows].rearrange("p (b n) -> p b n", n=rows)
27	    for i in (0, 1):
28	        for b in range(half):
29	            at = (i * half + b) * PART
30	            turned = s.matmul(out[:, b, :], vt[:rows, at : at + PART], env.tile("ident")[:rows, :rows], needs=(flat, *banks.needs(spare)), mark=b == half - 1)
31	        dst = env.tile("v")[:, i * half : (i + 1) * half, slots, :HEAD]
32	        tokens.append(s.do("act", env.nc.scalar.copy, dst, out.rearrange("p b (n e) -> p b n e", e=HEAD), needs=(turned,)))
33	        banks.release(spare, 1, tokens[-1])
34	    return tokens
~~~

attention.py lines 40-41 put the value jobs on banks 6 and 4, and qkv.py lines 21-22 free them with flat, an ACT token; units.py shows weigh and sum standing on PE before later turns with ACT waits. So in sdxl no printed line shows another wait of PE for the last reduce of unit 0 before turn(0). Does the kernel fail once found is dropped from the needs in turn_maxima?

In turn_maxima the token found makes PE wait until DVE has written the last of the columns of neg being turned. Bank 7 is freed before turn(0) in sdxl by the ACT token flat, which says nothing of that DVE reduce, and scores of block 2 end with it. Without found, PE may read column 2 of neg while DVE has yet to write it, with nothing in the printed lines ordering the two. The race detector should then report the write and the read of neg.

~~~diff
--- a/src/common/softmax.py
+++ b/src/common/softmax.py
@@ -9,7 +9,7 @@
     ident, row, at = s.env.tile("ident"), banks.flat(bank)[:1, :], 0
     for i, column in enumerate(columns):
         size = column.shape[0]
-        turned = s.matmul(row[:, at : at + size], column, ident[:size, :size], needs=(found, *banks.needs(bank)), mark=i == len(columns) - 1)
+        turned = s.matmul(row[:, at : at + size], column, ident[:size, :size], needs=(*banks.needs(bank),), mark=i == len(columns) - 1)
         at += size
     token = s.do("dve", s.env.nc.vector.tensor_copy, out, row[:, :at], needs=(turned,))
     banks.release(bank, 1, token)
~~~

The build likely succeeds and the simulator run likely stops with a data race, RaceCondition, between a DVE write and a PE read of neg0 or neg1 in an attention section; a read of uninitialized neg bytes is less likely.

~~~text
tile_stack_ast_sdxl_stablelm.py: 46 modules, 1810 lines
E   concourse.bass_interp.WorkerFailure: Worker process crashed during simulation: 1 (exit code 1), 2 (exit code 1), 3 (exit code 1), 4 (exit code 1), 5 (exit code 1), 6 (exit code 1), 7 (exit code 1), 8 (exit code 1)
E   Worker 1 raised RuntimeError: Attempt to read data for sbuf tensor neg0_321 (id: 37) accessed memory that's uninitialized [len(self.mem_ids) = 217]
E   caused by RuntimeError: in instruction I-335: OpDebugInfo(OpDebugInfoData { op_name: None, tensorizer_id: None, filename: Some("tile_stack_ast_sdxl_stablelm.py"), lineno: Some(147), bass_funcname: Some("common_section__Section.matmul"), kernel_name: Some("test_tile_stack_ast_sdxl_stablelm:timed_kernel/a0.qkv"), 
E   (The other workers' errors are in this exception's `raised`, and on stderr.)
1 failed
~~~

## Why

In src/common/softmax.py, turn_maxima passes found, the DVE token of the last reduce into the columns of neg being turned, to the PE matmuls, as both old turn methods passed least. Banks.needs only reads self.free, and the release follows the loop, so calling it per matmul changes no wait; the kernel passed. With found dropped, the run failed in a0.qkv: a Section.matmul read uninitialized bytes of neg0. That bears out the wait there; the runs do not isolate it in causal.py, nor the shared log and inverse steps.

The try's forecast slipped in ranking RaceCondition above an uninitialized read; the message printed was the latter.

In these runs the matmuls turning neg in units.py and causal.py held with the last reduce's token beside the bank's tokens; with the bank's tokens alone, a read of neg0 failed.

Read before the verdict: src/stablelm/causal.py:1-80, src/common/banks.py:1-25, src/common/section.py:1-75, src/common/units.py:1-80, src/build.py:130-209, src/build.py:20-99, src/common/arena.py:1-75.
